# Will this change to a Trainium2 kernel pass its check?

The kernel runs 3 model parts in a row (internvit, dcn, santa) on the 8 cores of one Trainium2 chip. It is written with Tile and Bass and kept as a source tree under src/, which a build step joins into one file. The check builds it, runs it in the instruction-level simulator with the race detector on, and compares the outputs with a reference. The source before the change passes.

## The change

~~~diff
--- a/src/dcn/cross0.py
+++ b/src/dcn/cross0.py
@@ -55,8 +55,8 @@
 def run(k, d):
     pp = k.arena.pp
     with k.flows.section("dcn_first") as f:
+        f.finish(f.pe.tick(warm(k, pp[1][:, 0, :], 24)), k.c.ones, pp[1])
         const = weights.columns(k, f, d, pp[0][:, 0, :].bitcast(BF16))
-        f.finish(f.pe.tick(warm(k, pp[1][:, 0, :], 20)), k.c.ones, pp[1])
         a = First(k, f, d, d.parts[0])
         a.cross(const)
         a.deep(const)
--- a/src/dcn/finish.py
+++ b/src/dcn/finish.py
@@ -49,12 +49,10 @@
         f.finish(t, p.y1, k.c.ident)
         f.finish(z, p.h2all, d.bn, d.bd3, k.stream.slot("d23"))
         keep(k, f, p, s.every1["A"], m)
-def run_others(k, d, s):
-    pp = k.arena.pp
-    with k.flows.section("dcn_rows") as f:
-        k.nc.scalar.preload_act_table_set(LOG_EXP)
-        c = rows(k, f, d, d.parts[2], [pp[3][:, 0, :]], s.every1["C"])
-        b = rows(k, f, d, d.parts[1], [pp[2][:, i, :] for i in range(2)], s.every1["B"])
-        f.finish(c, pp[3])
-        f.finish(b, pp[2], k.c.eps5)
+def run_rows(k, d, s, i, pair):
+    p = d.parts[i]
+    with k.flows.section("dcn_rows_" + p.name) as f:
+        if i == 1:
+            k.nc.scalar.preload_act_table_set(LOG_EXP)
+        f.finish(rows(k, f, d, p, [pair[:, b, :] for b in range(2)], s.every1[p.name]), pair, k.c.eps5)
 
--- a/src/internvit/enter.py
+++ b/src/internvit/enter.py
@@ -10,7 +10,6 @@
         k.stream.issue(f, "d1")
         turn, proj = Turn(k, f, v), Project(k, f, v)
         vbank = [pp[2][:, i, :].rearrange("p (b c) -> p b c", b=4) for i in range(2)]
-        proj.bias_rows(pp[2][:, 1, :])
         proj.scale_weights()
         turn.block(2)
         turn.block(3)
@@ -59,12 +58,10 @@
         f.finish(att.row[3], v.qa, pp[0], pp[3])
         f.finish(last, pp[1], v.qa, v.ka, v.va, v.pT, k.c.ident)
         f.finish(projected, v.xnT, v.srall, v.lift, k.c.invs, k.c.inv)
-        for mark in (proj.scaled, proj.biased):
-            f.finish(mark, v.wraw)
         f.finish(proj.done[0, 1, 1], v.rsb)
         f.finish(proj.done["v", 1], v.rscol)
         f.finish(proj.const, v.head, v.tail, k.c.rest, k.c.turn)
-        f.finish(proj.scaled, v.gain)
+        f.finish(proj.scaled, v.gain, v.wraw)
         f.finish(turned, v.cols1, v.cols1b)
-        f.finish(att.rowed, v.mneg, v.ws, v.brow, v.bsel, v.pk1, k.c.ones, k.c.neg, k.c.pos)
+        f.finish(att.rowed, v.mneg, v.ws, v.pk1, k.c.ones, k.c.neg)
 
--- a/src/internvit/ln1.py
+++ b/src/internvit/ln1.py
@@ -20,23 +20,24 @@
     quarter(0)
     k.spid = k.nc.sync.partition_id()
     xl = f.load(f.sp, k.sems.own[0], v.xl[:], x[bass.ds(k.spid * P, P), :])
-    for b, n in enumerate("qkv"):
-        f.finish(f.load(f.sp, k.sems.w[b], v.wraw[:, b], ins[cfg.N + "w_" + n].rearrange("(p j) c -> p j c", p=P)), v.wraw)
+    weights = [f.load(f.sp, k.sems.w[b], v.wraw[:, b], ins[cfg.N + "w_" + n].rearrange("(p j) c -> p j c", p=P)) for b, n in enumerate("qkv")]
+    for mark in weights:
+        f.finish(mark, v.wraw)
     for i in range(1, 4):
         quarter(i)
     pairs = x[0:384, :].rearrange("(n t) c -> t n c", t=2)
     for at, n, rows in ((0, 24, pairs[1]), (24, 24, pairs[0]), (48, 16, x[384:512, :]), (64, 64, x[512:1024, :])):
         own = f.load(f.sp, k.sems.own[1], v.xo[at : at + n, :], rows[bass.ds(k.spid * n, n), :])
     f.finish(own, v.xo)
-    return xl, e
+    return xl, e, weights
 def padding(k, v):
     with k.flows.section("vit_padding") as f:
         f.finish(f.dve.tick(k.nc.vector.memset(v.srall[:], 0.0)), v.srall)
         f.finish(f.dve.tick(k.nc.vector.memset(v.lift[:], 0.0)), v.lift)
-def statistics(k, v):
+def statistics(k, v, between):
     nc, c, pp = k.nc, k.c, k.arena.pp
     with k.flows.section("vit_statistics") as f:
-        xl, e = start_loads(k, f, v)
+        xl, e, weights = start_loads(k, f, v)
         fixed_parts(k, f, v)
         warm(k, pp[1][:, 0, :], 16)
         m = f.dve.tick(nc.vector.memset(v.bsel[:], 0.0))
@@ -44,6 +45,7 @@
         nc.vector.tensor_copy(v.gain[:], v.gb[:, 0, :])
         m = f.dve.tick(nc.vector.tensor_copy(v.bsel[:, :, 3:6], v.gb[:, 1, :].unsqueeze(2).broadcast_to([P, cfg.KB, 3])))
         f.finish(m, v.bsel, v.gain, v.gb, v.brow)
+        bsel = m
         f.dve.wait(statistics_of(k, f, v.st6, v.xl, 2, xl))
         m = aggregate(k, f, [v.mr[:, 0:2]], [v.st6[:]])
         f.act.wait(m)
@@ -61,6 +63,7 @@
         turn.block(0)
         turn.block(1)
         warm(k, pp[1][:, 0, :], 24)
+        between(f, bsel, *weights)
         f.pe.wait(m)
         out = pp[2][0:ROWS, 0, 0:P]
         t = f.pe.tick(nc.tensor.matmul(out, v.t9[:].rearrange("p a b -> p (a b)"), c.ident[:], start=True, stop=True))
--- a/src/internvit/mlp.py
+++ b/src/internvit/mlp.py
@@ -3,7 +3,7 @@
 from src.internvit.feed import Up, down
 from src.internvit.norm2 import Half
 from src.common.types import ACT, ALU, GELU, LOG_EXP, wide
-def first(k, v, m, fold):
+def first(k, v, m, fold, beside):
     nc, pp = k.nc, k.arena.pp
     k.pid = nc.vector.partition_id()
     with k.flows.section("vit_mlp_a") as f:
@@ -17,7 +17,8 @@
                 o = b.project(pp[3][:, 0, :].rearrange("p (k q) -> p k q", k=8))
                 f.finish(o, v.gotB, k.stream.slot("wo0"), k.stream.slot("wo1"))
                 b.residual()
-                f.sp.wait(o)
+                f.sp.wait(o, b.x2m)
+                beside(f)
             if g == 2:
                 b.mean()
                 b.center()
@@ -37,10 +38,9 @@
         done = down(k, f, m, pp[2], up.out)
         k.stream.issue(f, "sd1", share_a(k, f, m, pp[2], done, b.carried))
         f.finish(done, m.hid, *(k.stream.slot(f"down{j}") for j in range(4)))
-def second_up(k, m, beside):
+def second_up(k, m):
     pp = k.arena.pp
     with k.flows.section("vit_up_b") as f:
-        beside(f)
         up = Up(k, f, m, "B")
         for g in range(4):
             up.part(g)
--- a/src/internvit/qkv.py
+++ b/src/internvit/qkv.py
@@ -2,6 +2,15 @@
 from src.internvit.ln1 import ROWS
 from src.common.pe import accumulate
 from src.common.types import ALU, P
+def lift_rows(k):
+    return k.arena.pp[2][0:ROWS, 1, 0:384]
+def bias_rows(k, f, v, *ready):
+    nc, c, out = k.nc, k.c, lift_rows(k)
+    f.pe.wait(*ready)
+    for j in range(cfg.KB):
+        nc.tensor.matmul(out, v.bsel[:, j, :], v.wraw[:, :, j, :], start=j == 0, stop=False)
+    m = f.pe.tick(nc.tensor.matmul(out, c.pos[0:1, :], v.brow[0:1, :, :], start=False, stop=False))
+    f.finish(m, v.wraw, v.bsel, v.brow, c.pos, k.arena.pp[2])
 class Project:
     def __init__(self, k, f, v):
         self.k, self.f, self.v, self.done = k, f, v, {}
@@ -9,19 +18,13 @@
         self.halves = [rows[:, cfg.HALF * h : cfg.HALF * (h + 1)].rearrange("p (n t) -> p t n", t=2) for h in range(2)]
     def rows(self, half, b):
         return self.halves[half][:, b // 2, P * (b % 2) : P * (b % 2) + P]
-    def bias_rows(self, bank):
-        f, v, nc, c = self.f, self.v, self.k.nc, self.k.c
-        self.lifts = bank[0:ROWS, 0:384]
-        for j in range(cfg.KB):
-            nc.tensor.matmul(self.lifts, v.bsel[:, j, :], v.wraw[:, :, j, :], start=j == 0, stop=False)
-        self.biased = f.pe.tick(nc.tensor.matmul(self.lifts, c.pos[0:1, :], v.brow[0:1, :, :], start=False, stop=False))
     def scale_weights(self):
         f, v, nc = self.f, self.v, self.k.nc
         for j in range(cfg.KB):
             ins = nc.vector.tensor_scalar(v.ws[:, :, j, :], v.wraw[:, :, j, :], v.gain[:, j : j + 1], None, ALU.mult)
         self.scaled = f.dve.tick(ins)
     def lift(self):
-        f, v, nc, c, out = self.f, self.v, self.k.nc, self.k.c, self.lifts
+        f, v, nc, c, out = self.f, self.v, self.k.nc, self.k.c, lift_rows(self.k)
         f.pe.wait(self.scaled)
         for j in range(cfg.KB):
             ins = nc.tensor.matmul(out, c.neg[:], v.ws[:, :, j, :], start=False, stop=j == cfg.KB - 1)
--- a/src/schedule.py
+++ b/src/schedule.py
@@ -1,7 +1,7 @@
 import concourse.bass as bass
 from src.common.types import P
 from src.dcn import cross0, cross1, finish, weights
-from src.internvit import enter, half_b, ln1
+from src.internvit import enter, half_b, ln1, qkv
 from src.internvit import mlp as vmlp
 from src.internvit.attend import Attend
 from src.outputs import store
@@ -18,17 +18,17 @@
         internvit(k, line, v, m, d, s, att)
         tokens(k, line, m, d, s, dcn(k, line, m, d, s))
 def internvit(k, line, v, m, d, s, att):
-    ln1.statistics(k, v)
+    ln1.statistics(k, v, lambda f, *ready: qkv.bias_rows(k, f, v, *ready))
     line.gather(v.srall[0 : ln1.ROWS], v.sr[0 : ln1.ROWS], "R p c -> S p R c")
     enter.run(k, v, att)
     enter.to_owners(line, v.mixa, v.gotA)
     half_b.run(k, v, m, att)
     enter.to_owners(line, v.mixb, v.gotB)
     line.to_sibling(m.hA[:, 1], m.hA[:, 0])
-    vmlp.first(k, v, m, lambda f: weights.fold(k, f))
+    vmlp.first(k, v, m, lambda f: weights.fold(k, f), lambda f: small_loads(k, f, d, s))
     line.to_sibling(m.hB[:, 1], m.hB[:, 0])
     line.to_sibling(m.gA[:], m.sA[:])
-    vmlp.second_up(k, m, lambda f: small_loads(k, f, d, s))
+    vmlp.second_up(k, m)
     vmlp.total_a(k, m)
     for p in d.parts:
         line.gather(p.yT, getattr(m, "y0A" + p.name), "R p j q -> S p R j q")
@@ -78,15 +78,16 @@
     vmlp.total_b(k, m)
     smlp.own_rows(k, s, m)
     line.to_first(own_rows(s, m, "B"))
-    for what in ("1A", "0A", "0B"):
+    finish.run_rows(k, d, s, 1, k.arena.pp[0])
+    line.to_first(rows(s, b))
+    for what in ("1A", "0A", "0B", "1B"):
         store(k, s, what)
     smlp.run_down(k, s)
     line.swap(s.got0, s.part0, "R p s t -> s p R t")
     line.swap(s.got1, s.part1, "R p s t -> s p R t")
-    finish.run_others(k, d, s)
-    for p in (c, b):
-        line.to_first(rows(s, p))
-        store(k, s, "1" + p.name)
+    finish.run_rows(k, d, s, 2, k.arena.pp[2])
+    line.to_first(rows(s, c))
+    store(k, s, "1C")
     for i in range(2):
         reduce(k, s, i)
         y2 = ((s.every2a[i], P, s.y2a[i]), (s.every2b[i], 64, s.y2b[i]))
~~~

## Review

The change moves the bias matmuls of Project into the statistics section, moves small_loads into mlp.first, and splits run_others of dcn/finish.py. What order do the steps of src/schedule.py have before the change?

~~~text
$ cat -n src/schedule.py | sed -n '1,80p'
1	import concourse.bass as bass
2	from src.common.types import P
3	from src.dcn import cross0, cross1, finish, weights
4	from src.internvit import enter, half_b, ln1
5	from src.internvit import mlp as vmlp
6	from src.internvit.attend import Attend
7	from src.outputs import store
8	from src.santa import config as santa
9	from src.santa import mlp as smlp
10	from src.santa.down import reduce
11	from src.setup import arrivals, setup
12	def run(k):
13	    v, m, d, s = setup(k)
14	    pp, tiles = k.arena.pp, arrivals(v, m, d, s)
15	    att = Attend(k, v, (pp[0], pp[3]), [pp[2][:, i, :] for i in range(2)], [pp[1][:, i, :] for i in range(2)])
16	    ln1.padding(k, v)
17	    with k.x.line(len(tiles) + 1, [t[:] for t in tiles]) as line:
18	        internvit(k, line, v, m, d, s, att)
19	        tokens(k, line, m, d, s, dcn(k, line, m, d, s))
20	def internvit(k, line, v, m, d, s, att):
21	    ln1.statistics(k, v)
22	    line.gather(v.srall[0 : ln1.ROWS], v.sr[0 : ln1.ROWS], "R p c -> S p R c")
23	    enter.run(k, v, att)
24	    enter.to_owners(line, v.mixa, v.gotA)
25	    half_b.run(k, v, m, att)
26	    enter.to_owners(line, v.mixb, v.gotB)
27	    line.to_sibling(m.hA[:, 1], m.hA[:, 0])
28	    vmlp.first(k, v, m, lambda f: weights.fold(k, f))
29	    line.to_sibling(m.hB[:, 1], m.hB[:, 0])
30	    line.to_sibling(m.gA[:], m.sA[:])
31	    vmlp.second_up(k, m, lambda f: small_loads(k, f, d, s))
32	    vmlp.total_a(k, m)
33	    for p in d.parts:
34	        line.gather(p.yT, getattr(m, "y0A" + p.name), "R p j q -> S p R j q")
35	    vmlp.used_up(k, d.flag)
36	    line.meet(d.flags, d.flag)
37	def dcn(k, line, m, d, s):
38	    a, b, c = d.parts
39	    x1 = lambda p: line.gather(p.x1all, p.x1h, "R p m c -> S p R m c")
40	    d2 = lambda p: line.swap(p.d2got, p.d2p, "R p s c -> s p R c")
41	    st = lambda p: line.gather(p.stall[0 : p.rows], p.st[0 : p.rows], "R p b c -> S p R b c")
42	    h2 = lambda p: line.gather(p.h2all, p.h2, "R p c -> S p R c")
43	    cross0.run(k, d)
44	    for send in (x1, d2):
45	        send(a)
46	    for p in (b, c):
47	        x1(p)
48	    cross1.run_a(k, d, m)
49	    for send in (h2, st):
50	        send(a)
51	    for p in (b, c):
52	        d2(p)
53	    finish.run_a(k, d, s)
54	    line.gather(s.st3all[0 : a.rows], d.st3[0 : a.rows], "R p b c -> S p R b c")
55	    line.gather(s.yall, d.y1T, "R p m t -> S p R m t")
56	    line.keep_count()
57	    others = cross1.others(k, d, m, s)
58	    line.to_first(rows(s, a), own_rows(s, m, "A"))
59	    line.to_sibling(m.gB[:], m.sB[:])
60	    h2(b)
61	    return others
62	def small_loads(k, f, d, s):
63	    b_down = k.ins[santa.N + "b_down"]
64	    own = [(s.bd[:, P * i : P * i + P], b_down[bass.ds(k.spid * P + 1024 * i, P)]) for i in range(2)]
65	    f.finish(weights.load_rows(k, f, d, *own), s.bd)
66	def rows(s, p):
67	    every = s.every1[p.name]
68	    return lambda r: every[0 : p.rows, r], p.y1[0 : p.rows], every
69	def own_rows(s, m, half):
70	    every = s.every0[half]
71	    return lambda r: every[:, r], getattr(m, "y0r" + half)[:], every
72	def tokens(k, line, m, d, s, others):
73	    a, b, c = d.parts
74	    smlp.run_up(k, s, *others)
75	    line.gather(c.h2all, c.h2, "R p c -> S p R c")
76	    for p in (b, c):
77	        line.gather(p.stall[0 : p.rows], p.st[0 : p.rows], "R p b c -> S p R b c")
78	    vmlp.total_b(k, m)
79	    smlp.own_rows(k, s, m)
80	    line.to_first(own_rows(s, m, "B"))
~~~

The order of steps before the change was shown: statistics, gather, enter. The statistics section now ends with an open PSUM accumulation in bank pp[2][:, 1]. Which files exist in src/?

~~~text
$ wc -l src/*
    1 src/NAME
  206 src/build.py
   35 src/common/arena.py
   37 src/common/consts.py
   64 src/common/exchange.py
   49 src/common/flow.py
   17 src/common/kernel.py
   30 src/common/norm.py
   30 src/common/params.py
   18 src/common/pe.py
   29 src/common/stream.py
    9 src/common/types.py
    7 src/dcn/config.py
   75 src/dcn/cross0.py
   87 src/dcn/cross1.py
   59 src/dcn/finish.py
   12 src/dcn/parts.py
   41 src/dcn/plan.py
   16 src/dcn/rows.py
   21 src/dcn/weights.py
  103 src/internvit/attend.py
   17 src/internvit/config.py
   69 src/internvit/enter.py
   31 src/internvit/feed.py
   41 src/internvit/half_b.py
   99 src/internvit/ln1.py
   96 src/internvit/mlp.py
   53 src/internvit/norm2.py
   66 src/internvit/plan.py
   74 src/internvit/qkv.py
   23 src/main.py
   24 src/outputs.py
    8 src/santa/config.py
   35 src/santa/down.py
   46 src/santa/mlp.py
   29 src/santa/plan.py
   52 src/santa/up.py
   95 src/schedule.py
   35 src/setup.py
 1839 total
~~~

The list gives 39 files. Each section works with a flow object, whose code lies in src/common/flow.py. How does finish there treat a mark, and how does a section end?

~~~text
$ cat -n src/common/flow.py | sed -n '1,49p'
1	from contextlib import contextmanager
2	ENGINES = ("pe", "act", "dve", "pool", "sp")
3	SETS = 3
4	class Lane:
5	    def __init__(self, eng, sem, section):
6	        self.eng, self.sem, self.section, self.n, self.seen = eng, sem, section, 0, {}
7	    def tick(self, ins):
8	        ins.then_inc(self.sem, 1)
9	        self.n += 1
10	        return (self.sem, self.n, self.section)
11	    def wait(self, *marks):
12	        for mark in marks:
13	            if mark is not None and mark[2] == self.section and self.seen.get(id(mark[0]), 0) < mark[1]:
14	                self.seen[id(mark[0])] = mark[1]
15	                self.eng.wait_ge(mark[0], mark[1])
16	class Flow:
17	    def __init__(self, done, lanes, section):
18	        self.done, self.lanes, self.section, self.loads = done, lanes, section, {}
19	        for name, lane in lanes.items():
20	            setattr(self, name, lane)
21	    def load(self, lane, sem, out, in_):
22	        lane.eng.dma_start(out=out, in_=in_).then_inc(sem, 16)
23	        self.loads[sem] = self.loads.get(sem, 0) + 16
24	        return (sem, self.loads[sem], self.section)
25	    def finish(self, mark, *tensors):
26	        self.done.setdefault(mark[:2], []).extend(t[:] for t in tensors)
27	    def end(self, *tensors, lanes=ENGINES):
28	        for name in lanes:
29	            if self.lanes[name].n:
30	                self.finish((self.lanes[name].sem, self.lanes[name].n), *tensors)
31	class Flows:
32	    def __init__(self, tc):
33	        nc = tc.nc
34	        self.tc, self.count = tc, 0
35	        self.engines = dict(pe=nc.tensor, act=nc.scalar, dve=nc.vector, pool=nc.gpsimd, sp=nc.sync)
36	        self.sems = [{e: tc.alloc_semaphore(f"{e}{i}") for e in ENGINES} for i in range(SETS)]
37	    @contextmanager
38	    def section(self, name):
39	        sems = self.sems[self.count % SETS]
40	        self.count += 1
41	        done = {}
42	        flow = Flow(done, {e: Lane(self.engines[e], sems[e], self.count) for e in ENGINES}, self.count)
43	        with self.tc.tile_critical(name=name, done=done):
44	            yield flow
45	            for lane in flow.lanes.values():
46	                if lane.n:
47	                    done.setdefault((lane.sem, lane.n), [])
48	            for sem, n in flow.loads.items():
49	                done.setdefault((sem, n), [])
~~~

finish records a mark with tensors in done, wait ignores a mark of another section, and the five lane semaphores rotate over three sets by section count; each count starts at zero again. The moved bias matmuls sit in the statistics section. What does src/internvit/ln1.py do in its sections before the change?

~~~text
$ cat -n src/internvit/ln1.py | sed -n '1,80p'
1	import concourse.bass as bass
2	from src.internvit import config as cfg
3	from src.common.norm import aggregate
4	from src.common.norm import statistics as statistics_of
5	from src.common.pe import warm
6	from src.common.types import ACT, LOG_EXP, P
7	ROWS = 9
8	DVE_COPIES = (3, 5)
9	def start_loads(k, f, v):
10	    ins, x, v.loaded = k.ins, k.ins[cfg.N + "x"], []
11	    def quarter(i):
12	        v.loaded.append(f.load(f.sp, k.sems.x[i], v.xs[i][:], x[256 * i : 256 * i + 256, :].rearrange("(p t) c -> p t c", t=2)))
13	        f.finish(v.loaded[i], v.xs[i])
14	    for i, n in enumerate(("g_a", "b_a")):
15	        f.load(f.act, k.sems.early, v.gb[:, i, :], ins[cfg.N + n].rearrange("(p j) -> p j", p=P))
16	    for b, n in enumerate("qkv"):
17	        e = f.load(f.act, k.sems.early, v.brow[0:1, b, :], ins[cfg.N + "b_" + n].rearrange("(o c) -> o c", o=1))
18	    k.nc.scalar.preload_act_table_set(LOG_EXP)
19	    f.finish(k.late.load(f, f.act, k.sems.late), v.pk1)
20	    quarter(0)
21	    k.spid = k.nc.sync.partition_id()
22	    xl = f.load(f.sp, k.sems.own[0], v.xl[:], x[bass.ds(k.spid * P, P), :])
23	    for b, n in enumerate("qkv"):
24	        f.finish(f.load(f.sp, k.sems.w[b], v.wraw[:, b], ins[cfg.N + "w_" + n].rearrange("(p j) c -> p j c", p=P)), v.wraw)
25	    for i in range(1, 4):
26	        quarter(i)
27	    pairs = x[0:384, :].rearrange("(n t) c -> t n c", t=2)
28	    for at, n, rows in ((0, 24, pairs[1]), (24, 24, pairs[0]), (48, 16, x[384:512, :]), (64, 64, x[512:1024, :])):
29	        own = f.load(f.sp, k.sems.own[1], v.xo[at : at + n, :], rows[bass.ds(k.spid * n, n), :])
30	    f.finish(own, v.xo)
31	    return xl, e
32	def padding(k, v):
33	    with k.flows.section("vit_padding") as f:
34	        f.finish(f.dve.tick(k.nc.vector.memset(v.srall[:], 0.0)), v.srall)
35	        f.finish(f.dve.tick(k.nc.vector.memset(v.lift[:], 0.0)), v.lift)
36	def statistics(k, v):
37	    nc, c, pp = k.nc, k.c, k.arena.pp
38	    with k.flows.section("vit_statistics") as f:
39	        xl, e = start_loads(k, f, v)
40	        fixed_parts(k, f, v)
41	        warm(k, pp[1][:, 0, :], 16)
42	        m = f.dve.tick(nc.vector.memset(v.bsel[:], 0.0))
43	        f.dve.wait(m, e)
44	        nc.vector.tensor_copy(v.gain[:], v.gb[:, 0, :])
45	        m = f.dve.tick(nc.vector.tensor_copy(v.bsel[:, :, 3:6], v.gb[:, 1, :].unsqueeze(2).broadcast_to([P, cfg.KB, 3])))
46	        f.finish(m, v.bsel, v.gain, v.gb, v.brow)
47	        f.dve.wait(statistics_of(k, f, v.st6, v.xl, 2, xl))
48	        m = aggregate(k, f, [v.mr[:, 0:2]], [v.st6[:]])
49	        f.act.wait(m)
50	        m = f.act.tick(nc.scalar.activation(v.lnv[:], v.mr[:, 1:2], ACT.Ln, bias=c.eps6[:]))
51	        f.act.wait(m)
52	        nc.scalar.activation(v.mr[:, 1:2], v.lnv[:], ACT.Exp, scale=0.5)
53	        m = f.act.tick(nc.scalar.activation(v.mr[:, 2:3], v.lnv[:], ACT.Exp, scale=-0.5))
54	        f.dve.wait(m)
55	        m = f.dve.tick(nc.vector.tensor_copy(v.t9[:, :, 0], v.mr[:]))
56	        nc.vector.tensor_copy(v.t9[:, :, 2], v.mr[:])
57	        f.dve.wait(m)
58	        m = f.dve.tick(nc.vector.tensor_sub(v.t9[:, :, 1], v.mr[:], v.t9[:, :, 0]))
59	        turn = Turn(k, f, v)
60	        f.pe.wait(v.loaded[0])
61	        turn.block(0)
62	        turn.block(1)
63	        warm(k, pp[1][:, 0, :], 24)
64	        f.pe.wait(m)
65	        out = pp[2][0:ROWS, 0, 0:P]
66	        t = f.pe.tick(nc.tensor.matmul(out, v.t9[:].rearrange("p a b -> p (a b)"), c.ident[:], start=True, stop=True))
67	        f.dve.wait(t)
68	        m = f.dve.tick(nc.vector.tensor_copy(v.sr[0:ROWS, :], out))
69	        f.finish(m, v.sr, v.mr, v.t9, v.lnv, v.xl, v.st6, c.eps6, pp[2])
70	        f.finish(t, c.ident, c.ones, pp[1])
71	        for b, pair in ((0, pp[0]), (1, pp[3])):
72	            f.finish(turn.out[b], v.xnT, pair)
73	def fixed_parts(k, f, v):
74	    parts = ((v.va[:, 0, :, 64:128], 1.0, ()), (v.va[:, 1, :, 0:64], 1.0, (v.va,)), (v.mneg[:], 0.0, (v.mneg,)))
75	    parts += ((v.ka[64:128, :, :], 0.0, ()), (v.qa[64:128, :, :], 0.0, (v.qa,)), (v.ka[64:65, :, :], 1.0, (v.ka,)))
76	    for part, value, tensors in parts:
77	        m = f.pool.tick(k.nc.gpsimd.memset(part, value))
78	        f.pool.wait(m)
79	        f.finish(m, *tensors)
80	class Turn:
~~~

The statistics section writes pp[2] bank 0 at lines 65 and 66 of src/internvit/ln1.py, and warm writes pp[1]. The bsel mark follows a wait on e, so brow is loaded by then. There is a second change: small_loads moves into mlp.first. How does src/internvit/mlp.py order the loads and the SP waits there?

~~~text
$ cat -n src/internvit/mlp.py | sed -n '1,80p'
1	from src.dcn.parts import COLUMNS as PARTS
2	from src.internvit import config as cfg
3	from src.internvit.feed import Up, down
4	from src.internvit.norm2 import Half
5	from src.common.types import ACT, ALU, GELU, LOG_EXP, wide
6	def first(k, v, m, fold):
7	    nc, pp = k.nc, k.arena.pp
8	    k.pid = nc.vector.partition_id()
9	    with k.flows.section("vit_mlp_a") as f:
10	        nc.scalar.preload_act_table_set(GELU)
11	        b = Half(k, f, v, m, "B", pp[3][:, 1, 0:128], f.dve)
12	        up = Up(k, f, m, "A")
13	        for g in range(4):
14	            up.part(g)
15	            up.gelu(g)
16	            if g == 1:
17	                o = b.project(pp[3][:, 0, :].rearrange("p (k q) -> p k q", k=8))
18	                f.finish(o, v.gotB, k.stream.slot("wo0"), k.stream.slot("wo1"))
19	                b.residual()
20	                f.sp.wait(o)
21	            if g == 2:
22	                b.mean()
23	                b.center()
24	        nc.scalar.preload_act_table_set(LOG_EXP)
25	        b.variance()
26	        b.finish()
27	        k.stream.issue(f, "sd0", b.h)
28	        b.carry()
29	        fold(f)
30	        nc.scalar.preload_act_table_set(GELU)
31	        f.finish(up.done[3], m.hA, *(k.stream.slot(f"up{j}") for j in range(4)))
32	        f.finish(b.rsm, pp[3], k.c.eps6)
33	        f.finish(b.sqm, m.xhB)
34	        f.finish(b.varied, m.xhB, m.sqB, m.rsB, k.c.ones)
35	        f.finish(b.carried, m.rsB, m.cB, m.x2B, v.xb, m.db)
36	        f.finish(up.out[3], pp[0], pp[1])
37	        done = down(k, f, m, pp[2], up.out)
38	        k.stream.issue(f, "sd1", share_a(k, f, m, pp[2], done, b.carried))
39	        f.finish(done, m.hid, *(k.stream.slot(f"down{j}") for j in range(4)))
40	def second_up(k, m, beside):
41	    pp = k.arena.pp
42	    with k.flows.section("vit_up_b") as f:
43	        beside(f)
44	        up = Up(k, f, m, "B")
45	        for g in range(4):
46	            up.part(g)
47	            up.gelu(g)
48	        done = down(k, f, m, pp[3], up.out, range(8))
49	        f.finish(done, m.hid, pp[3], k.stream.slot("down0"), k.stream.slot("down1"))
50	        f.finish(up.done[3], m.hB, *(k.stream.slot(f"up{j}") for j in range(4)))
51	        f.finish(up.out[3], m.hid, k.late.cols, pp[0], pp[1])
52	def used_up(k, flag):
53	    with k.flows.section("vit_used_up") as f:
54	        f.finish(f.pool.tick(k.nc.gpsimd.memset(flag[:], 1.0)), flag)
55	def share_a(k, f, m, pair, done, carried):
56	    nc = k.nc
57	    out = pair[:].rearrange("p b (m q) -> p (b m) q", m=4)
58	    ls = wide(k.late.block(cfg.N + "ls_m", cfg.KB), cfg.OWN)
59	    c, x2, s = m.cA, m.x2A, m.sA
60	    f.dve.wait(done, carried)
61	    sent = f.dve.tick(nc.vector.tensor_mul(s[:], out[:, :, 64:128], ls))
62	    f.finish(sent, s)
63	    t = f.dve.tick(nc.vector.tensor_mul(c[:], out[:, :, 0:64], ls))
64	    f.dve.wait(t)
65	    o = f.dve.tick(nc.vector.tensor_add(c[:], c[:], x2[:]))
66	    f.finish(o, c, x2, pair, k.late.cols)
67	    return sent
68	def share_b(k, f, m, pair):
69	    nc, dve, act = k.nc, [], []
70	    for bank in (0, 1):
71	        mine, his = slice(4 * bank, 4 * bank + 4), range(4 - 4 * bank, 8 - 4 * bank)
72	        out = [pair[:, i, :].rearrange("p (m q) -> p m q", m=4) for i in (bank, 1 - bank)]
73	        f.dve.wait(*act)
74	        ls = wide(k.late.block(cfg.N + "ls_m", cfg.KB)[:, mine], cfg.OWN)
75	        dve.append(f.dve.tick(nc.vector.tensor_mul(m.cB[:, mine, :], out[0][:, :, 0:64], ls)))
76	        f.act.wait(*dve[:bank])
77	        for i, j in enumerate(his):
78	            ins = nc.scalar.activation(m.sB[:, j, :], out[1][:, i, 64:128], ACT.Identity, scale=k.late.col(cfg.N + "ls_m", j))
79	        act.append(f.act.tick(ins))
80	    f.finish(dve[1], m.cB, pair, k.late.cols)
~~~

small_loads calls load_rows of weights. What does src/dcn/weights.py issue, on which engine and into which memory?

~~~text
$ cat -n src/dcn/weights.py | sed -n '1,21p'
1	from src.dcn import config as cfg
2	from src.common.types import ALU, P
3	def fold(k, f):
4	    nc = k.nc
5	    for key in ("c0", "d1"):
6	        w = k.stream.view(key)
7	        k.stream.ready(f.dve, key)
8	        m = f.dve.tick(nc.vector.tensor_add(w[:, 0:8, :], w[:, 0:8, :], w[:, 8:16, :]))
9	        f.finish(m, k.stream.slot(key))
10	def load_rows(k, f, d, *more):
11	    k.tail.load(f, f.sp, k.sems.tail)
12	    rows = [(t[:], k.ins[cfg.N + n][:]) for t, n in ((d.gn, "g_n"), (d.bn, "b_n"), (d.bd3, "b_d3"))]
13	    for t, row in (*rows, *more):
14	        mark = f.load(f.sp, k.sems.tail, t, row.partition_broadcast(P))
15	    f.finish(mark, d.pk2, d.gn, d.bn, d.bd3)
16	    return mark
17	def columns(k, f, d, psum):
18	    nc = k.nc
19	    m = k.tail.turn(f, None, psum)
20	    f.dve.wait(m)
21	    return f.dve.tick(nc.vector.tensor_scalar(d.bc0[:], k.tail.block(cfg.N + "b_c0", 2), 1.0, None, ALU.add))
~~~

The loads of small_loads must land in memory that is free earlier than before. The placement of s.bd and of the dcn rows decides the hazard of the earlier loads. How does src/dcn/plan.py place its tiles?

~~~text
$ cat -n src/dcn/plan.py | sed -n '1,41p'
1	from src.common.types import BF16, F32
2	PER = {"A": 24, "B": 24, "C": 16}
3	def parts(name, shape, dtype, *at):
4	    return {name + p: (shape(per, per // 16 + per // 24), dtype, a) for (p, per), a in zip(PER.items(), at, strict=True)}
5	PLACES = {
6	    **parts("yT", lambda n, b: [8, 8, n], BF16, 0, 3072, 6144),
7	    **parts("own", lambda n, b: [2, 8 * n], BF16, 55296, 56064, 56832),
8	    **parts("x1", lambda n, b: [2, 8 * n], F32, 57344, 63488, 62464),
9	    **parts("x1h", lambda n, b: [2, 8 * n], BF16, 65536, 66304, 67072),
10	    **parts("h1", lambda n, b: [2, 8 * n], BF16, 67584, 68352, 44544),
11	    "flag": ([1], F32, 69120),
12	    "gn": ([256], BF16, 69632),
13	    "bn": ([256], BF16, 70144),
14	    "bd3": ([256], BF16, 70656),
15	    "pk2": ([128], BF16, 72192),
16	    "cols2": ([47], F32, 72448),
17	    "flags": ([8, 1], F32, 76256),
18	    **parts("stall", lambda n, b: [8, b, 6], F32, 76512, 76896, 73152),
19	    "st3": ([2, 6], F32, 77280),
20	    **parts("st", lambda n, b: [b, 6], F32, 77376, 77440, 77344),
21	    **parts("mv", lambda n, b: [b, 2], F32, 77504, 77536, 77632),
22	    **parts("rs", lambda n, b: [b], F32, 77568, 77600, 77792),
23	    "bc0": ([2], F32, 77728),
24	    **parts("h2all", lambda n, b: [8, 8 * n], BF16, 79872, 82944, 86016),
25	}
26	OVER_UP = {
27	    **parts("x1all", lambda n, b: [8, 2, 8 * n], BF16, 0, 6144, 12288),
28	    **parts("d2got", lambda n, b: [8, 8 * n], BF16, 16384, 19456, 22528),
29	    **parts("d2p", lambda n, b: [8, 8 * n], BF16, 24576, 27648, 30720),
30	}
31	OVER_C0 = {
32	    **parts("x2", lambda n, b: [2, 8 * n], F32, 0, 1536, 3072),
33	    "xpA": ([2, 256], F32, 4096),
34	    "xpB": ([2, 256], F32, 6144),
35	}
36	LATER = {
37	    **parts("y1", lambda n, b: [b, 256], BF16, 40960, 41984, 43008),
38	    **parts("h2", lambda n, b: [8 * n], BF16, 43520, 43904, 44288),
39	    "xpC": ([1, 256], F32, 63488),
40	    "y1T": ([2, 192], BF16, 49152),
41	}
~~~

s.bd belongs to the santa tiles. How does src/santa/plan.py place them?

~~~text
$ cat -n src/santa/plan.py | sed -n '1,29p'
1	from src.common.types import BF16, F32
2	PLACES = {
3	    "part0": ([8, 192], BF16, 51200),
4	    "part1": ([8, 192], BF16, 54272),
5	    "y2a0": ([128], BF16, 57344),
6	    "y2a1": ([128], BF16, 57600),
7	    "y2b0": ([128], BF16, 57856),
8	    "y2b1": ([128], BF16, 58112),
9	    "bd": ([256], BF16, 72640),
10	}
11	OVER_Y = {"every0A": ([8, 512], BF16, 0)}
12	OVER_UP = {
13	    "yall": ([8, 2, 192], BF16, 0),
14	    "every1B": ([8, 2, 256], BF16, 6144),
15	    "st3all": ([8, 2, 6], F32, 16384),
16	    "mv": ([2, 2], F32, 16768),
17	    "rs": ([2], F32, 16800),
18	    "every1C": ([8, 1, 256], BF16, 16896),
19	    "tt": ([4, 192], F32, 24576),
20	    "hid": ([8, 192], BF16, 27648),
21	    "res": ([2, 192], BF16, 30720),
22	}
23	OVER_SLOTS = {
24	    6: {"got0": ([8, 192], BF16, 0), "got1": ([8, 192], BF16, 3072)},
25	    7: {"every0B": ([8, 512], BF16, 0)},
26	    8: {"h": ([16, 192], BF16, 0)},
27	    11: {"every1A": ([8, 2, 256], BF16, 0)},
28	    12: {f"every2{h}{i}": ([8, 128], BF16, 2048 * (2 * "ab".index(h) + i)) for h in "ab" for i in range(2)},
29	}
~~~

The vit tiles may lie on the same bytes as the tiles loaded earlier. How does src/internvit/plan.py place them?

~~~text
$ cat -n src/internvit/plan.py | sed -n '1,66p'
1	from src.common.types import BF16, F32
2	ENTER = {
3	    "xnT": ([8, 1024], BF16, 0),
4	    **{f"xs{i}": ([2, 1024], BF16, 16384 + 4096 * i) for i in range(4)},
5	    "rsb": ([2, 512], F32, 32768),
6	    "xl": ([1024], BF16, 36864),
7	    "pT": ([4, 512], BF16, 81920),
8	    "rc": ([512], F32, 86016),
9	    "wraw": ([3, 8, 128], BF16, 38912),
10	    "ws": ([3, 8, 128], BF16, 45056),
11	    "qa": ([2, 1024], BF16, 51200),
12	    "ka": ([2, 1024], BF16, 55296),
13	    "va": ([2, 8, 128], BF16, 59392),
14	    "srall": ([8, 128], BF16, 63488),
15	    "mixa": ([512], BF16, 63488),
16	    "mixb": ([512], BF16, 64512),
17	    "gotA": ([8, 64], BF16, 65536),
18	    "gotB": ([8, 64], BF16, 66560),
19	    "xo": ([1024], BF16, 67584),
20	    "xb": ([8, 128], F32, 69632),
21	    "lift": ([384], BF16, 69632),
22	    "head": ([384], BF16, 70400),
23	    "tail": ([384], F32, 71168),
24	    "sr": ([128], BF16, 72704),
25	    "bsel": ([8, 9], BF16, 72960),
26	    "rscol": ([8], F32, 73120),
27	    "lnv": ([1], F32, 73152),
28	    "t9": ([3, 3], BF16, 73184),
29	    "pk1": ([128], BF16, 73984),
30	    "gain": ([8], F32, 74496),
31	    "gb": ([2, 8], BF16, 74592),
32	    "cols1": ([64], F32, 74656),
33	    "cols1b": ([64], BF16, 74912),
34	    "brow": ([3, 128], BF16, 75168),
35	    "st6": ([2, 6], F32, 76000),
36	    "mr": ([3], F32, 76064),
37	    "mneg": ([2, 4, 72], BF16, 76512),
38	}
39	MLP = {
40	    "hA": ([2, 8, 64], BF16, 79872),
41	    "xhA": ([8, 64], BF16, 49152),
42	    "xhB": ([8, 64], BF16, 82944),
43	    "sqA": ([8, 64], BF16, 50176),
44	    "sqB": ([8, 64], BF16, 84992),
45	    "rsA": ([64], F32, 73728),
46	    "rsB": ([64], F32, 86272),
47	    "x2A": ([8, 64], F32, 40960),
48	    "cA": ([8, 64], F32, 43008),
49	    "x2B": ([8, 64], F32, 45056),
50	    "cB": ([8, 64], F32, 47104),
51	    "sA": ([8, 64], BF16, 49152),
52	    "sB": ([8, 64], BF16, 50176),
53	    "hid": ([16, 128], BF16, 51200),
54	    "y0AA": ([8, 24], BF16, 59392),
55	    "y0AB": ([8, 24], BF16, 59776),
56	    "y0AC": ([8, 16], BF16, 60160),
57	    "y0A": ([8, 64], BF16, 60416),
58	    "y0rA": ([512], BF16, 59392),
59	    "y0B": ([8, 64], BF16, 60416),
60	    "y0rB": ([512], BF16, 61440),
61	    "hB": ([2, 8, 64], BF16, 67584),
62	    "ob": ([8], F32, 77664),
63	    "db": ([8], F32, 77696),
64	    "gA": ([8, 64], BF16, 77824),
65	    "gB": ([8, 64], BF16, 78848),
66	}
~~~

Plans show v.xb at 69632 to 73728, which covers d.gn, d.bn, d.bd3, d.pk2 and s.bd, so the earlier loads overwrite v.xb inside vit_mlp_a. What is b.x2m in src/internvit/norm2.py, and what reads v.xb there?

~~~text
$ cat -n src/internvit/norm2.py | sed -n '1,53p'
1	from src.internvit import config as cfg
2	from src.common.norm import center, column_sums, inverse_root
3	from src.common.pe import accumulate
4	from src.common.types import ALU, P, wide
5	class Half:
6	    def __init__(self, k, f, v, m, name, stats, helper):
7	        self.k, self.f, self.v, self.m, self.stats, self.helper = k, f, v, m, stats, helper
8	        self.s = slice(0, 64) if name == "A" else slice(64, 128)
9	        self.got = getattr(v, "got" + name)
10	        for n in ("x2", "c", "xh", "sq", "rs", "h", "s"):
11	            setattr(self, "t" + n if n in "hs" else n, getattr(m, n + name))
12	    def wide(self, name):
13	        return wide(self.k.late.block(cfg.N + name, cfg.KB), cfg.OWN)
14	    def project(self, bank, blocks=range(cfg.KB)):
15	        f, k = self.f, self.k
16	        w = [k.stream.view("wo0"), k.stream.view("wo1")]
17	        for i, m in enumerate(blocks):
18	            ins = accumulate(k, bank[:, i, :], ((w[j // 4][:, j % 4, m * P : (m + 1) * P], self.got[:, j, :]) for j in range(cfg.KB)))
19	        self.projected, self.bank = f.pe.tick(ins), bank
20	        return self.projected
21	    def residual(self, blocks=range(cfg.KB)):
22	        f, nc, v = self.f, self.k.nc, self.v
23	        f.dve.wait(self.projected)
24	        for i, m in enumerate(blocks):
25	            ins = nc.vector.scalar_tensor_tensor(self.x2[:, m, :], self.bank[:, i, :], self.k.late.col(cfg.N + "ls_a", m), v.xb[:, m, self.s], ALU.mult, ALU.add)
26	        self.x2m = f.dve.tick(ins)
27	        self.helper.wait(self.x2m)
28	        copy = nc.scalar.copy if self.helper is f.act else self.helper.eng.tensor_copy
29	        b = slice(blocks[0], blocks[-1] + 1)
30	        self.xhm = self.helper.tick(copy(self.xh[:, b, :], self.x2[:, b, :]))
31	    def mean(self):
32	        self.summed = column_sums(self.k, self.f, self.stats[:, 0:64], self.xh, self.xhm)
33	    def center(self):
34	        f, nc = self.f, self.k.nc
35	        self.cm, self.sqm = center(self.k, f, self.c, self.x2, self.stats[:, 0:64], cfg.D, self.sq, self.helper, self.summed, self.x2m)
36	        f.dve.wait(self.sqm)
37	        self.cg = f.dve.tick(nc.vector.tensor_mul(self.c[:], self.c[:], self.wide("g_m")))
38	    def variance(self, beside=None):
39	        self.varied = column_sums(self.k, self.f, self.stats[:, 64:128], self.sq, self.sqm)
40	        if beside:
41	            beside()
42	        self.rsm = inverse_root(self.k, self.f, self.rs[:], self.stats[:, 64:128], self.k.c.eps6, self.varied, 1.0 / cfg.D)
43	    def finish(self):
44	        f, nc = self.f, self.k.nc
45	        f.dve.wait(self.rsm, self.cg)
46	        t = f.dve.tick(nc.vector.tensor_mul(self.c[:], self.c[:], self.rs[:].unsqueeze(1).broadcast_to([P, cfg.KB, cfg.OWN])))
47	        f.dve.wait(t)
48	        self.h = f.dve.tick(nc.vector.tensor_add(self.th[:, 0], self.c[:], self.wide("b_m")))
49	        f.finish(self.h, self.th)
50	    def carry(self):
51	        f, nc = self.f, self.k.nc
52	        f.dve.wait(self.cm, self.xhm)
53	        self.carried = f.dve.tick(nc.vector.tensor_add(self.x2[:], self.x2[:], wide(self.m.db[:], cfg.OWN)))
~~~

The third change splits run_others and moves part B ahead of run_down onto pp[0]. What does src/santa/mlp.py do with the banks and tiles?

~~~text
$ cat -n src/santa/mlp.py | sed -n '1,46p'
1	import concourse.bass as bass
2	from src.dcn.rows import turn_own
3	from src.santa.down import down
4	from src.santa.up import Norm, spread, up
5	def run_up(k, s, b, c):
6	    pp, nc = k.arena.pp, k.nc
7	    with k.flows.section("santa_up") as f:
8	        def evacuate():
9	            b.within(f).evacuate()
10	            c.within(f).evacuate()
11	        def statistics():
12	            b.statistics()
13	            c.statistics()
14	        def keep():
15	            b.keep()
16	            c.keep()
17	        rows = spread(k, f, s, pp[2], evacuate)
18	        norm = Norm(k, f, s, rows, pp[2])
19	        c.total()
20	        c.hidden()
21	        b.turn()
22	        c.turn()
23	        f.pe.wait(c.summed)
24	        banks = [pp[i // 2][:, i % 2, :].rearrange("p (m q) -> p m q", m=2) for i in range(4)]
25	        hid = up(k, f, s, norm, banks, statistics, keep)
26	        k.stream.issue(f, "sd3", norm.h[2])
27	        blocks = s.yall[:].rearrange("p r m t -> p (r m) t")
28	        for i in range(2):
29	            m = f.dve.tick(nc.vector.tensor_copy(s.res[:, i : i + 1, :], blocks[:, bass.ds(k.pid + 8 * i, 1), :]))
30	        f.finish(m, s.res, s.yall)
31	        f.finish(c.kept, pp[3])
32	        f.finish(norm.last, pp[2], s.mv, s.st3all)
33	        f.finish(norm.h[15], s.tt, s.rs, k.c.eps5)
34	        f.finish(hid[-1], pp[0], pp[1], s.hid, k.tail.cols)
35	        f.end(s.h, k.c.identf, k.c.ident, *(k.stream.slot(f"su{j}") for j in range(4)), lanes=("pe",))
36	def own_rows(k, s, vm):
37	    with k.flows.section("vit_rows") as f:
38	        f.finish(turn_own(k, f, vm.y0B, vm.y0rB, s.every0["B"], k.arena.pp[2][:, 0, :]), k.arena.pp[2])
39	def run_down(k, s):
40	    pp = k.arena.pp
41	    with k.flows.section("santa_down") as f:
42	        banks = [pp[2 + i // 2][:, i % 2, :] for i in range(4)]
43	        z, last = down(k, f, s, banks)
44	        for m in last:
45	            f.finish(m, pp[2], pp[3])
46	        f.finish(z, s.hid, *(k.stream.slot(f"sd{j}") for j in range(4)))
~~~

pp[0] now serves part B right after santa_up, whose finish at src/santa/mlp.py line 34 lists pp[0] at hid[-1]. On which engines does up evacuate the banks?

~~~text
$ cat -n src/santa/up.py | sed -n '1,52p'
1	from src.santa import config as cfg
2	from src.common.norm import aggregate, inverse_root
3	from src.common.types import ACT, ALU, GELU, P
4	def spread(k, f, s, bank, beside):
5	    nc, c = k.nc, k.c
6	    m = aggregate(k, f, [s.mv[0:96, b, :] for b in range(2)], [s.st3all[0:96, :, b, :] for b in range(2)])
7	    r = inverse_root(k, f, s.rs[0:96], s.mv[0:96, :, 1], c.eps5[0:96], m)
8	    nc.scalar.preload_act_table_set(GELU)
9	    beside()
10	    f.pe.wait(m, r)
11	    for i in range(2):
12	        for b in range(2):
13	            col = s.mv[0:96, b, 0:1] if i == 0 else s.rs[0:96, b : b + 1]
14	            ins = nc.tensor.matmul(bank[:, i, 96 * b : 96 * b + 96], col.broadcast_to([96, P]), c.identf[0:96, 0:96], start=b == 0, stop=b == 1, skip_group_check=True)
15	    return f.pe.tick(ins)
16	class Norm:
17	    def __init__(self, k, f, s, spread, rows):
18	        self.k, self.f, self.s, self.spread, self.rows, self.h = k, f, s, spread, rows, {}
19	    def block(self, j):
20	        k, f, s, nc = self.k, self.f, self.s, self.k.nc
21	        t = s.tt[:, j % 4, :]
22	        f.dve.wait(self.spread, self.h.get(j - 4))
23	        m = f.dve.tick(nc.vector.tensor_tensor(t, s.yall[:, j // 2, j % 2, :], self.rows[:, 0, 0:192], ALU.subtract))
24	        f.dve.wait(m)
25	        m = self.last = f.dve.tick(nc.vector.tensor_tensor(t, t, self.rows[:, 1, 0:192], ALU.mult))
26	        f.act.wait(m)
27	        self.h[j] = f.act.tick(nc.scalar.activation(s.h[:, j, :], t, ACT.Identity, bias=k.tail.col(cfg.N + "b_m", j), scale=k.tail.col(cfg.N + "g_m", j)))
28	def up(k, f, s, norm, banks, between, behind):
29	    nc = k.nc
30	    w = [k.stream.view(f"su{j}") for j in range(4)]
31	    def mul(m, j):
32	        return nc.tensor.matmul(banks[m // 2][:, m % 2, 0:192], w[j // 4][:, j % 4, m * P : (m + 1) * P], s.h[:, j, :], start=j == 0 and m % 2 == 0, stop=j == 15, skip_group_check=True)
33	    for j in range(12):
34	        norm.block(j)
35	        if j == 3:
36	            between()
37	        f.pe.wait(norm.h[j])
38	        for m in range(8):
39	            mul(m, j)
40	    for j in range(12, 16):
41	        norm.block(j)
42	    behind()
43	    out = []
44	    for bank in range(4):
45	        for m in (2 * bank, 2 * bank + 1):
46	            for j in range(12, 16):
47	                f.pe.wait(norm.h[j])
48	                ins = mul(m, j)
49	        f.act.wait(f.pe.tick(ins))
50	        for m in (2 * bank, 2 * bank + 1):
51	            out.append(f.act.tick(nc.scalar.activation(s.hid[:, m, :], banks[bank][:, m % 2, 0:192], ACT.Gelu_apprx_tanh, bias=k.tail.col(cfg.N + "b_up", m))))
52	    return out
~~~

The Gelu reads of up release pp[0] on ACT. The bodies of src/outputs.py and src/common/stream.py stayed unread. Does the check agree that each moved access is still ordered?

## Verdict

1. The change moves the bias matmuls into vit_statistics, small_loads into vit_mlp_a, part B of run_others ahead of santa_down onto pp[0], and warm ahead of columns.
2. Bias: PE waits for the three weight marks and bsel, whose DVE tick follows wait(e), so brow is loaded. The open sums keep pp[2] bank 1; t9 uses bank 0, Turn pp[0] and pp[3], warm pp[1]. Lift follows on PE. The new PE mark lists wraw, bsel, brow, pos and pp[2].
3. Weightiest: gn, bn, bd3, pk2 and bd (69632 to 73152) lie on v.xb (69632 to 73728). b.carried guarded this before. Now SP waits for b.x2m, the DVE tick after the last read of xb (norm2.py 25, 26). The wait needs nothing later from SP.
4. pp[0] is released by the last Gelu of santa_up on ACT, listed at mlp.py 34; down uses pp[2] and pp[3].
5. Open but light: the unread bodies of the stores and of the stream. Likely passes.

Forecast: passes.

## The check

~~~text
tile_stack_internvit_dcn_santa.py: 37 modules, 1673 lines
Relative error of output 0 in the simulator: 2.665e-03
Relative error of output 1 in the simulator: 4.486e-03
Relative error of output 2 in the simulator: 5.110e-03
1 passed
~~~

## What the pass rests on

The check passed with errors up to 5.110e-03, so it found no unordered access in the changed kernel; the bodies left unread were not explained by that. Does taking b.x2m out of the SP wait in src/internvit/mlp.py leave the reads of v.xb at norm2.py line 25 unordered with the loads of small_loads?

The SP wait on b.x2m in vit_mlp_a holds the row loads of small_loads until DVE has read v.xb in b.residual. The tiles d.gn, d.bn, d.bd3, d.pk2 and s.bd lie on the bytes of v.xb, and Tile orders nothing inside one body. Without b.x2m, SP waits for the PE mark o alone, which DVE also waits for before it reads v.xb, so loads and reads run beside each other. The kernel should fail with a data race on these bytes.

~~~diff
--- a/src/internvit/mlp.py
+++ b/src/internvit/mlp.py
@@ -17,7 +17,7 @@
                 o = b.project(pp[3][:, 0, :].rearrange("p (k q) -> p k q", k=8))
                 f.finish(o, v.gotB, k.stream.slot("wo0"), k.stream.slot("wo1"))
                 b.residual()
-                f.sp.wait(o, b.x2m)
+                f.sp.wait(o)
                 beside(f)
             if g == 2:
                 b.mean()
~~~

The build should succeed, and the run should stop with a RaceCondition between an SP load into the bytes from 69632 on, likely d.pk2 or d.gn, and the DVE read of v.xb at norm2.py line 25.

~~~text
tile_stack_internvit_dcn_santa.py: 37 modules, 1673 lines
E   concourse.bass_interp.WorkerRaceCondition: Worker process crashed during simulation: 1 (exit code 1), 2 (exit code 1), 3 (exit code 1), 4 (exit code 1), 5 (exit code 1), 6 (exit code 1), 7 (exit code 1), 8 (exit code 1)
E   Worker 1 raised bass_rust.RaceCondition: Single-core race (core 0)
E   WRITE(timed_kernel/dcn_gn_229) without proper synchronization with prior op READ(timed_kernel/vit_xb_169) which is DVE instruction #100, but this WRITE is only synchronized with DVE instructions through #99. The current op is SDMA packets on HWDGE queue of SP (qSPDynamicHW) engines 0,1,2,3,4,5,6,7,8,9,10,11,12,13,14,15 (#38 on engine 0).
E   Prior Instruction I-1584 : DVE TensorScalarPtr wait:S[pe1]>=22 out=[dt.float32@timed_kernel/mlp_x2B_196_set:[[512, 128], [1, 64]]] in=[dt.float32@pp3_set:[[1024, 128], [1, 64]], dt.float32@timed_kernel/vit_cols1_181_set:[[64, 128], [1, 1]], dt.float32@timed_kernel/vit_xb_169_set+64:[[1024, 128], [1, 64]]] op0=AluOpType.mult reverse0=False op1=AluOpType.add reverse1=False apply_transpose=False is_tensor_scalar_addr=False is_scalar_tensor_tensor=True is_tensor_tensor_scan=False negate_second_output=False  layer=timed_kernel
E   Current Instruction I-1602 :  SP DMACopy out=[dt.bfloat16@timed_kernel/dcn_gn_229_set:[[256, 128], [1, 256]]] in=[dt.bfloat16@dcn_g_n_set:[[0, 128], [1, 256]]] queue=qSPDynamicHW mode=Copy oob_is_err=True cce_op=AluOpType.bypass single_packet=False ant_dge_precooked=True  update:S[tail]+=16 layer=timed_kernel
E   Prior READ AP: PhysicalAccessPattern(ap=[[1024, 128], [1, 64]], offset=64, dtype=dt.float32, dynamic_ap_info=None, memref='timed_kernel/vit_xb_169', memsetref='timed_kernel/vit_xb_169_set', shape_register=None, bass_ap=None)
E   Current WRITE AP: PhysicalAccessPattern(ap=[[256, 128], [1, 256]], offset=0, dtype=dt.bfloat16, dynamic_ap_info=None, memref='timed_kernel/dcn_gn_229', memsetref='timed_kernel/dcn_gn_229_set', shape_register=None, bass_ap=None)
E   Shadow view of prior READ:799
E   Shadow view of current WRITE:888
E   Prior Instruction Traceback:
E     File "test_sim_stack_internvit_dcn_santa.py", line 1161, in test_tile_stack_internvit_dcn_santa
E       _rtest()
E     File "test_sim_stack_internvit_dcn_santa.py", line 867, in test_tile_stack_internvit_dcn_santa
E       _ret = tile_stack_internvit_dcn_santa_kernel(tc, ins, outs)
E     File "src/main.py:23, in tile_stack_internvit_dcn_santa_kernel
E       schedule__run(k)
E     File "src/schedule.py:18, in schedule__run
E       schedule__internvit(k, line, v, m, d, s, att)
E     File "src/schedule.py:28, in schedule__internvit
E       internvit_mlp__first(k, v, m, lambda f: dcn_weights__fold(k, f), lambda f: schedule__small_loads(k, f, d, s))
E     File "src/internvit/mlp.py:19, in internvit_mlp__first
E       b.residual()
E     File "src/internvit/norm2.py:25, in residual
E       ins = nc.vector.scalar_tensor_tensor(self.x2[:, m, :], self.bank[:, i, :], self.k.late.col(internvit_config__N + "ls_a", m), v.xb[:, m, self.s], common_types__ALU.mult, common_types__ALU.add)
E   Current Instruction Traceback:
E     File "test_sim_stack_internvit_dcn_santa.py", line 1161, in test_tile_stack_internvit_dcn_santa
E       _rtest()
E     File "test_sim_stack_internvit_dcn_santa.py", line 867, in test_tile_stack_internvit_dcn_santa
E       _ret = tile_stack_internvit_dcn_santa_kernel(tc, ins, outs)
E     File "src/main.py:23, in tile_stack_internvit_dcn_santa_kernel
E       schedule__run(k)
E     File "src/schedule.py:18, in schedule__run
E       schedule__internvit(k, line, v, m, d, s, att)
E     File "src/schedule.py:28, in schedule__internvit
E       internvit_mlp__first(k, v, m, lambda f: dcn_weights__fold(k, f), lambda f: schedule__small_loads(k, f, d, s))
E     File "src/internvit/mlp.py:21, in internvit_mlp__first
E       beside(f)
E     File "src/schedule.py:28, in <lambda>
E       internvit_mlp__first(k, v, m, lambda f: dcn_weights__fold(k, f), lambda f: schedule__small_loads(k, f, d, s))
E     File "src/schedule.py:65, in schedule__small_loads
...
E     File "src/common/flow.py:22, in load
E       lane.eng.dma_start(out=out, in_=in_).then_inc(sem, 16)
E   caused by RuntimeError: in instruction I-1602: OpDebugInfo(OpDebugInfoData { op_name: None, tensorizer_id: None, filename: Some("tile_stack_internvit_dcn_santa.py"), lineno: Some(136), bass_funcname: Some("common_flow__Flow.load"), kernel_name: Some("test_tile_stack_internvit_dcn_santa:timed_kernel"), 
E   (The other workers' errors are in this exception's `raised`, and on stderr.)
1 failed
~~~

## Why

In src/internvit/mlp.py the row loads of small_loads now start on SP inside vit_mlp_a, over the bytes of v.xb. The wait f.sp.wait(o, b.x2m) puts them behind the DVE tick that follows the last read of v.xb in b.residual. With b.x2m taken out, worker 1 raised RaceCondition: the write of dcn_gn was ordered with DVE through instruction 99, while the read of vit_xb was instruction 100. The passing run covers the moved bias matmuls and the early part B on pp[0], but no run isolates what orders them. The row loads held in the later section vit_up_b, with v.xb listed under b.carried, and behind b.x2m within vit_mlp_a; they failed within vit_mlp_a behind a wait for o alone.

Read before the verdict: src/schedule.py:1-80, src/common/flow.py:1-49, src/internvit/ln1.py:1-80, src/internvit/mlp.py:1-80, src/dcn/weights.py:1-21, src/dcn/plan.py:1-41, src/santa/plan.py:1-29, src/internvit/plan.py:1-66, src/internvit/norm2.py:1-53, src/santa/mlp.py:1-46, src/santa/up.py:1-52.
